# Will this change to a Trainium2 kernel pass its check?

The kernel runs 3 model parts in a row (pe, gru, lumina) on the 8 cores of one Trainium2 chip. It is written with Tile and Bass and kept as a source tree under src/, which a build step joins into one file. The check builds it, runs it in the instruction-level simulator with the race detector on, and compares the outputs with a reference. The source before the change passes.

## The change

~~~diff
--- a/src/common/banks.py
+++ b/src/common/banks.py
@@ -9,11 +9,13 @@
     ("max", (0, 1, 2, 3), "qkv", "att", ("tile", "q", "k")),
     ("score", (4, 5), "att", "att", ()),
     ("out", (6, 7), "att", "att", ()),
-    ("own", (2, 3), "wo", "wo", ()),
-    ("wo", (0, 1, 2, 3), "wo", "wo", ("own",)),
+    ("own", (2, 3), "att", "att", ("max",)),
+    ("wo", (0, 1, 2, 3), "wo", "wo", ()),
+    ("norm_b", (0, 1), "wo", "wo", ("wo",)),
+    ("wo_b", (6,), "wo", "wo", ()),
     ("norm", (4, 5), "wo", "wo", ()),
     ("mod", (7,), "wo", "up", ()),
-    ("warm_wo", (6,), "wo", "wo", ()),
+    ("warm_wo", (3,), "wo", "wo", ("wo",)),
     ("up", (0, 1, 2, 3, 6, 7, 4, 5), "up", "up", ("mod",)),
     ("down", (0, 1, 2, 3), "down", "down", ()),
     ("rows0", (4, 7), "gru_out", "gru_out", ()),
--- a/src/common/norm.py
+++ b/src/common/norm.py
@@ -16,7 +16,13 @@
     k.act.after(k.act, m)
     m = k.act.mark(nc.scalar.activation(out=rstd, in_=ln, func=ACT.Exp, scale=-0.5))
     return m
-def feature_norm(k, x, x_mark, parts, c, sq, ln, rstd, chunks, n, width, eps, banks, out, gain, bias, idle=None):
+def finish(steps):
+    while True:
+        try:
+            next(steps)
+        except StopIteration as end:
+            return end.value
+def feature_norm(k, x, x_mark, parts, c, sq, ln, rstd, chunks, n, width, eps, banks, out, gain, bias):
     nc, sb = k.nc, k.sb
     total = sums(k, parts, banks[0], n)
     mean = sb.bank(banks[0])[:, 0:n].unsqueeze(1).broadcast_to([P, chunks, n])
@@ -27,16 +33,13 @@
         centred[a] = k.dve.mark(
             nc.vector.scalar_tensor_tensor(out=c[:, a:b], in0=mean[:, a:b], scalar=-1.0 / width, in1=x[:, a:b], op0=ALU.mult, op1=ALU.add)
         )
-    if idle:
-        idle(0)
-    for a, b in ((0, half), (half, chunks)):
         k.act.after(k.dve, centred[a])
         m = k.act.mark(nc.scalar.activation(out=sq[:, a:b], in_=c[:, a:b], func=ACT.Square))
         squares += [(sq[:, i], k.act, m) for i in range(a, b)]
+    yield
     total = sums(k, squares, banks[1], n)
-    if idle:
-        idle(1)
     m = root(k, banks[1], n, total, width, eps, ln, rstd)
+    yield
     k.dve.after(k.act, m)
     k.dve.after(k.dve, centred[half])
     scaled = [k.dve.mark(nc.vector.tensor_mul(c[:, a:b], c[:, a:b], rstd.unsqueeze(1).broadcast_to([P, half, n]))) for a, b in ((0, half), (half, chunks))]
@@ -47,22 +50,23 @@
             last = affine(k, line, out[:, i], c[:, i], gain(i), bias(i))
         marks.append((line, last))
     return marks
-def short_norm(k, x_mark, x, xb, c, sq, ln, rstd, chunks, n, width, eps, banks, out, gain, bias, idle, follow):
+def short_norm(k, x_mark, x, xb, c, sq, ln, rstd, chunks, n, width, eps, banks, out, gain, bias, follow):
     nc, sb, half = k.nc, k.sb, chunks // 2
     wide = lambda column: column.unsqueeze(2).broadcast_to([P, column.shape[1], n])
     row = lambda ap, count=chunks: ap.unsqueeze(1).broadcast_to([P, count, n])
     total = sums(k, [(xb[:, i], k.dve, x_mark - 1) for i in range(chunks)], banks[0], n)
-    idle(0)
     k.dve.after(k.pe, total)
     k.dve.after(k.dve, x_mark)
     centred = k.dve.chain(nc.vector.scalar_tensor_tensor(out=c, in0=row(sb.bank(banks[0])[:, 0:n]), scalar=-1.0 / width, in1=x, op0=ALU.mult, op1=ALU.add))
     k.act.after(k.dve, centred)
     squared = k.act.mark(nc.scalar.activation(out=sq, in_=c, func=ACT.Square))
+    yield
     total = sums(k, [(sq[:, i], k.act, squared) for i in range(chunks)], banks[1], n)
-    idle(1)
     m = root(k, banks[1], n, total, width, eps, ln, rstd)
     k.dve.after(k.act, squared)
-    k.dve.chain(nc.vector.tensor_mul(c, c, wide(gain)))
+    gained = k.dve.mark(nc.vector.tensor_mul(c, c, wide(gain)))
+    yield
+    k.dve.after(k.dve, gained)
     k.dve.after(k.act, m)
     for i, part in enumerate((slice(0, half), slice(half, chunks))):
         k.dve.chain(nc.vector.tensor_mul(c[:, part], c[:, part], row(rstd, half)))
--- a/src/gru/layer.py
+++ b/src/gru/layer.py
@@ -6,7 +6,7 @@
     up = k.up_done
     for items, mark in ((load.input_weights(k), up[0]), (load.recurrent_weights(k), up[3]), (between, up[7]), (load.output_weights(k), up[7])):
         for key, out, in_ in items:
-            k.stream.push(key, out, in_, [(k.pe, mark)])
+            k.stream.push(key, out, in_, [(k.pe, mark), (k.dve, k.x2_moved)])
 def small_loads(k, free):
     batch = Batch(k.tc, "gru_small")
     for line, mark in free:
--- a/src/lumina/load.py
+++ b/src/lumina/load.py
@@ -9,9 +9,8 @@
     w, sb = k.ins["lumina_w_o"], k.sb
     return [("l_w_o0", sb.l_w_o[:, 0], w[0:128, :]), ("l_w_o1", sb.l_w_o[0:64, 1], w[128:192, :])]
 def mod_weights(k):
-    sb, src = k.sb, rows(k, "lumina_w_mod")
-    parts = ((sb.l_w_mod1, 768, 256), (sb.l_w_mod0, 0, 640), (sb.l_w_mod2, 640, 128), (sb.l_w_mod3, 1024, 128))
-    return [(f"l_mod{i}", dst[:, :, :], src[:, :, at : at + n]) for i, (dst, at, n) in enumerate(parts)]
+    src = rows(k, "lumina_w_mod")
+    return [(f"l_mod{i}", k.sb.l_w_mod[:, 4 * i : 4 * i + 4], src[:, 4 * i : 4 * i + 4]) for i in range(3)]
 def mlp_weights(k):
     sb, out = k.sb, []
     for key, dst, name in (("l_gate", sb.l_w_gate, "lumina_w_gate"), ("l_up", sb.l_w_up, "lumina_w_up")):
--- a/src/lumina/mod.py
+++ b/src/lumina/mod.py
@@ -16,13 +16,11 @@
     return k.pool.mark(nc.gpsimd.tensor_scalar_mul(sb.l_silu[:, :], sb.l_c0[:, :], 0.5))
 def chunk(k, j, silu):
     nc, sb = k.nc, k.sb
-    w, key, at = {5: (sb.l_w_mod2, "l_mod2", 0), 6: (sb.l_w_mod1, "l_mod0", 0), 7: (sb.l_w_mod1, "l_mod0", 1), 8: (sb.l_w_mod3, "l_mod3", 0)}.get(
-        j, (sb.l_w_mod0, "l_mod1", j)
-    )
     k.pe.after(k.pool, silu)
-    k.stream.wait(k.pe, key)
+    for i in range(3):
+        k.stream.wait(k.pe, f"l_mod{i}")
     for c in range(KC):
-        inst = nc.tensor.matmul(sb.bank(BANK)[:, j : j + 1], lhsT=w[:, c, at * P : (at + 1) * P], rhs=sb.l_silu[:, c : c + 1], start=(c == 0), stop=(c == KC - 1))
+        inst = nc.tensor.matmul(sb.bank(BANK)[:, j : j + 1], lhsT=sb.l_w_mod[:, c, j * P : (j + 1) * P], rhs=sb.l_silu[:, c : c + 1], start=(c == 0), stop=(c == KC - 1))
     return inst
 def columns(k, silu, blocks):
     for j in blocks:
--- a/src/lumina/output.py
+++ b/src/lumina/output.py
@@ -35,9 +35,13 @@
         chunks = slice(6 * half, 6 * half + 6)
         k.pool.after(k.dve, mark)
         k.x.gather(f"h2{'ab'[half]}", sb.l_h2all[:, :, chunks].rearrange("p r c t -> p r (c t)"), sb.l_h2[:, chunks].rearrange("p c t -> p (c t)"), (k.pool, "att1"))
-    norm.short_norm(
+    steps = norm.short_norm(
         k, x2_mark, sb.l_x2[:, :, :], sb.l_x2b[:, :, :], sb.l_c[:, :, :], sb.l_sq2[:, :, :], sb.l_rstd[:, 1], sb.l_rstd[:, 0], KC, OWN, WIDTH,
-        consts.eps(k, EPS), BANKS_NORM, sb.l_h2[:, :, :], sb.l_g2[:, :], mod.vector(k, SHIFT_M, 0, KC), lambda i: warm(k, BANK_SPARE, (4, 8)[i]), gather,
+        consts.eps(k, EPS), BANKS_NORM, sb.l_h2[:, :, :], sb.l_g2[:, :], mod.vector(k, SHIFT_M, 0, KC), gather,
     )
+    for count in (4, 8):
+        next(steps)
+        warm(k, BANK_SPARE, count)
+    norm.finish(steps)
     return x2_mark
 
--- a/src/lumina/plan.py
+++ b/src/lumina/plan.py
@@ -6,10 +6,7 @@
 ROWS = (
     ("l_w_qkv", W0, (P, 12, 576), BF, "down", "l_qkv"),
     ("l_w_o", W0 + 13824, (P, 2, 1536), BF, "down", "l_wo"),
-    ("l_w_mod0", A0 + 29184, (P, 12, 640), BF, "wo", "wo"),
-    ("l_w_mod3", A0 + 44544, (P, 12, 128), BF, "wo", "wo"),
-    ("l_w_mod1", 4096, (P, 12, 256), BF, "att", "wo"),
-    ("l_w_mod2", A0 + 20736, (P, 12, 128), BF, "wo", "wo"),
+    ("l_w_mod", W_DN + 32768, (P, 12, 1152), BF, "att", "wo"),
     ("l_w_gate", W0 + 47616, (P, 12, 512), BF, "gru", "l_ff"),
     ("l_w_up", W0 + 59904, (P, 12, 512), BF, "gru", "l_ff"),
     ("l_w_down", W0 + 72192, (P, 4, 1536), BF, "gru", "l_down"),
--- a/src/main.py
+++ b/src/main.py
@@ -17,7 +17,7 @@
         self.pool, self.sp = Line(tc, nc.gpsimd, "pool"), Line(tc, nc.sync, "sp")
         self.stream, self.x = Stream(tc, self.sp), Exchange(tc, nc)
         self.up_done, self.wo_done, self.down_done, self.cols, self.mod, self.norms, self.send_free = {}, 0, 0, 0, 0, None, 0
-        self.gains = 0
+        self.gains = self.x2_moved = 0
         self.sb = Arena(tc.nc, [*consts.ROWS, *vectors.ROWS, *pe_plan.ROWS, *gru_plan.ROWS, *lumina_plan.ROWS])
         consts.name_matrices(self.sb)
 def input_shard_spec():
--- a/src/pe/attention.py
+++ b/src/pe/attention.py
@@ -83,7 +83,7 @@
     k.pe.after(k.pool, p.blank)
     k.pe.after(k.act, n.copied[TILES - 1])
     return State(k)
-def run(k, p, s):
+def run(k, p, s, after_maxes):
     for i in (1, 2):
         p.turns[i, 1].hold(k.pe)
     for which in range(2):
@@ -104,6 +104,8 @@
             p.late[i]()
         while maxes and len(maxes) > beside - (i + 1) * beside / (len(units) - SPARE):
             maxes.pop(0)()
+            if not maxes:
+                after_maxes()
         if 2 <= i < len(units) + 2:
             job, t, tiles = units[i - 2]
             k.pe.after(k.dve, p.values[2])
--- a/src/pe/layer.py
+++ b/src/pe/layer.py
@@ -32,29 +32,25 @@
     k.pe.after(k.act, projected.tables)
     k.cols = vectors.turn(k, loads.late, project.BANK_SPARE)
     silu = mod.condition(k, (k.pool, k.cols))
-    attention.run(k, projected, s)
-    k.sp.after(k.pe, projected.last)
-    k.sp.after(k.pe, projected.turns[2, 0].turned)
-    k.sp.after(k.dve, projected.turns[2, 0].raw)
-    load.own_rows(k, loads.own)
-    for key, out, in_ in (*load.down_weights(k)[4:], *lumina_load.mod_weights(k)[:1]):
-        k.stream.push(key, out, in_)
-    mod_loads = lumina_load.mod_weights(k)
-    k.x.departed(k.sp, k.x.sent)
-    for (key, out, in_), free in zip(mod_loads[1:3], ((k.pe, s.weighed[2, 1, 9]), (k.dve, s.divided[2, 1]))):
-        k.stream.push(key, out, in_, [free])
-    x_mark = output.own_transposed(k, loads.own, (s.max_ring.read[s.max_ring.count - 1],) * 2)
-    k.stream.push(*mod_loads[3], [(k.dve, x_mark)])
-    warm(k, attention.BANKS_SCORE[1], 7)
-    def idle(i):
-        if i == 0:
-            k.pe.after(k.dve, s.divided[2, 1])
-            mod.columns(k, silu, (6, 7))
-            warm(k, banks.of("warm_wo"), 4)
-        else:
-            k.mod = mod.columns(k, silu, (0, 1, 2, 3, 4, 5, 8))
-            warm(k, banks.of("warm_wo"), 4)
-    h2 = output.run(k, x_mark, s, idle)
+    own = []
+    def after_maxes():
+        k.sp.after(k.pe, projected.last)
+        k.sp.after(k.pe, projected.turns[2, 0].turned)
+        k.sp.after(k.dve, projected.turns[2, 0].raw)
+        load.own_rows(k, loads.own)
+        for key, out, in_ in lumina_load.mod_weights(k):
+            k.stream.push(key, out, in_)
+        own.append(output.own_transposed(k, loads.own, s.max_ring.read[s.max_ring.count - 1]))
+    attention.run(k, projected, s, after_maxes)
+    for h in range(2):
+        k.pe.after(k.dve, s.divided[2, h])
+    def columns(*blocks):
+        def call():
+            k.mod = mod.columns(k, silu, blocks)
+        return call
+    h2 = output.run(k, own[0], (columns(0, 1, 2), columns(3, 4, 5), columns(6, 7, 8)))
+    for key, out, in_ in load.down_weights(k)[4:]:
+        k.stream.push(key, out, in_, [(k.pe, k.mod)])
     tables.use(k, tables.GELU)
     act, x2_mark = mlp.up(k, h2, (mod.BANK, mod.send(k, k.mod, h2)))
     tables.use(k, tables.GATES)
--- a/src/pe/mlp.py
+++ b/src/pe/mlp.py
@@ -23,7 +23,8 @@
             k.up_done[j // 4] = k.pe.n
     bias = sb.v_bdls[:, :].unsqueeze(2).broadcast_to([P, KC, OWN])
     k.dve.after(*ready[-1])
-    return act, k.dve.mark(nc.vector.tensor_tensor(out=sb.pe_x2[:, :, :], in0=sb.pe_x2[:, :, :], in1=bias, op=ALU.add))
+    k.x2_moved = k.dve.mark(nc.vector.tensor_tensor(out=sb.pe_x2[:, :, :], in0=sb.pe_x2e[:, :, :], in1=bias, op=ALU.add))
+    return act, k.x2_moved
 def down(k, act, x2_mark, follow):
     nc, sb = k.nc, k.sb
     y = {}
--- a/src/pe/output.py
+++ b/src/pe/output.py
@@ -1,49 +1,78 @@
 from src.common import banks, consts, norm, vectors
 from src.common.names import ALU, P
 from src.pe.config import EPS, KC, OWN, WIDTH
-BANKS, BANKS_OWN, BANKS_NORM = banks.of("wo"), banks.of("own"), banks.of("norm")
+BANKS, BANK_B, BANKS_OWN, BANKS_NORM, BANKS_NORM_B = (banks.of(name) for name in ("wo", "wo_b", "own", "norm", "norm_b"))
+A, B = slice(0, P), slice(P, OWN)
 def own_transposed(k, batch, free):
     nc, sb = k.nc, k.sb
     batch.done(k.pe)
+    k.pe.after(*free)
     for half in range(2):
         ps = sb.bank_bf(BANKS_OWN[half])[:, 0 : 4 * OWN].rearrange("p (k t) -> p k t", k=4)
-        k.pe.after(*free[half])
         for i in range(4):
             c = 4 * half + i
             nc.tensor.transpose(ps[:, i, 0:P], sb.pe_xo[:, 0, c * P : (c + 1) * P], sb.k_ident[:, :])
             inst = nc.tensor.transpose(ps[:, i, P:OWN], sb.pe_xo[0:32, 1, c * P : (c + 1) * P], sb.k_ident[0:32, 0:32])
         k.dve.after(k.pe, k.pe.mark(inst))
-        mark = k.dve.mark(nc.vector.tensor_copy(sb.pe_xT[:, 4 * half : 4 * half + 4], ps))
+        rows, bias = slice(4 * half, 4 * half + 4), sb.v_bols[:, 4 * half : 4 * half + 4].unsqueeze(2).broadcast_to([P, 4, OWN])
+        k.dve.after(k.pool, k.cols)
+        mark = k.dve.mark(nc.vector.tensor_tensor(out=sb.pe_x2e[:, rows], in0=ps, in1=bias, op=ALU.add))
     return mark
-def run(k, x_mark, attention, idle):
+def first_tokens(k, x_mark):
     nc, sb = k.nc, k.sb
-    bias = sb.v_bols[:, :].unsqueeze(2).broadcast_to([P, KC, OWN])
-    k.dve.after(k.dve, x_mark)
-    k.dve.after(k.pool, k.cols)
-    for h in range(2):
-        k.dve.after(k.pe, attention.weighed[2, h, 9])
-    added = k.dve.mark(nc.vector.tensor_tensor(out=sb.pe_x2[:, :, :], in0=sb.pe_xT[:, :, :], in1=bias, op=ALU.add))
-    for j in range(3):
+    for j in range(2):
         k.x.arrived(k.pe, f"mix{j}")
     for i in range(2):
         k.stream.wait(k.pe, f"w_o{i}")
     k.pe.after(k.dve, x_mark)
+    k.dve.after(k.dve, x_mark)
     read, parts = {}, []
     for m in range(KC):
-        ps = sb.bank(BANKS[m % 4])[:, 0:OWN]
+        ps = sb.bank(BANKS[m % 4])[:, 0:P]
         k.pe.after(k.dve, read.get(m - 4))
         for r in range(KC):
-            inst = nc.tensor.matmul(ps, lhsT=sb.w_o[:, r, m * P : (m + 1) * P], rhs=sb.pe_mixall[:, r], start=(r == 0), stop=(r == KC - 1))
+            inst = nc.tensor.matmul(ps, lhsT=sb.w_o[:, r, m * P : (m + 1) * P], rhs=sb.pe_mixall[:, r, A], start=(r == 0), stop=(r == KC - 1))
         k.dve.after(k.pe, k.pe.mark(inst))
-        k.dve.after(k.dve, added)
-        read[m] = k.dve.mark(
-            nc.vector.scalar_tensor_tensor(out=sb.pe_x2[:, m], in0=ps, scalar=vectors.col(k, "pe_ls_a", m), in1=sb.pe_x2[:, m], op0=ALU.mult, op1=ALU.add)
-        )
+        x = sb.pe_x2e[:, m, A]
+        read[m] = k.dve.mark(nc.vector.scalar_tensor_tensor(out=x, in0=ps, scalar=vectors.col(k, "pe_ls_a", m), in1=x, op0=ALU.mult, op1=ALU.add))
         k.act.after(k.dve, read[m])
-        parts.append((sb.pe_x2b[:, m], k.act, k.act.mark(nc.scalar.copy(sb.pe_x2b[:, m], sb.pe_x2[:, m]))))
-    k.wo_done = k.pe.n
-    return norm.feature_norm(
-        k, sb.pe_x2[:, :, :], read[KC - 1], parts, sb.pe_c[:, :, :], sb.pe_sq[:, :, :], sb.pe_rstd[:, 1], sb.pe_rstd[:, 0], KC, OWN, WIDTH,
-        consts.eps(k, EPS), BANKS_NORM, sb.pe_h2[:, :, :], lambda i: vectors.col(k, "pe_g_m", i), lambda i: vectors.col(k, "pe_b_m", i), idle,
+        parts.append((sb.pe_x2b[:, m, A], k.act, k.act.mark(nc.scalar.copy(sb.pe_x2b[:, m, A], x))))
+    return read[KC - 1], parts
+def last_tokens(k):
+    nc, sb = k.nc, k.sb
+    k.x.arrived(k.pe, "mix2")
+    n = OWN - P
+    ps = sb.bank(BANK_B)[:, 0 : KC * n].rearrange("p (m t) -> p m t", t=n)
+    for m in range(KC):
+        for r in range(KC):
+            w = sb.w_o[:, r, m * P : (m + 1) * P]
+            inst = nc.tensor.matmul(ps[:, m], lhsT=w, rhs=sb.pe_mixall[:, r, B], start=m + r == 0, stop=r == KC - 1, skip_group_check=True)
+    k.wo_done = k.pe.mark(inst)
+    k.dve.after(k.pe, k.wo_done)
+    x, t, scale = sb.pe_x2e[:, :, B], sb.pe_cb[:, :, :], vectors.col(k, "pe_ls_a", 0, KC).unsqueeze(2).broadcast_to([P, KC, n])
+    k.dve.chain(nc.vector.tensor_mul(t, ps, scale))
+    k.dve.mark(nc.vector.tensor_add(sb.pe_x2b[:, :, B], t, x))
+    return k.dve.mark(nc.vector.tensor_add(x, t, x))
+def run(k, x_mark, beside):
+    sb, eps = k.sb, consts.eps(k, EPS)
+    mark, parts = first_tokens(k, x_mark)
+    first = norm.feature_norm(
+        k, sb.pe_x2e[:, :, A], mark, parts, sb.pe_c[:, :, :], sb.pe_sq[:, :, A], sb.pe_rstd[:, 1, A], sb.pe_rstd[:, 0, A], KC, P, WIDTH,
+        eps, BANKS_NORM, sb.pe_h2[:, :, A], lambda i: vectors.col(k, "pe_g_m", i), lambda i: vectors.col(k, "pe_b_m", i),
     )
+    next(first)
+    beside[0]()
+    mark, ready = last_tokens(k), []
+    next(first)
+    last = norm.short_norm(
+        k, mark, sb.pe_x2e[:, :, B], sb.pe_x2b[:, :, B], sb.pe_cb[:, :, :], sb.pe_sq[:, :, B], sb.pe_rstd[:, 1, B], sb.pe_rstd[:, 0, B], KC, OWN - P,
+        WIDTH, eps, BANKS_NORM_B, sb.pe_h2[:, :, B], vectors.col(k, "pe_g_m", 0, KC), vectors.col(k, "pe_b_m", 0, KC), lambda i, m: ready.append((k.dve, m)),
+    )
+    next(last)
+    beside[1]()
+    next(last)
+    marks = norm.finish(first)
+    beside[2]()
+    norm.finish(last)
+    return [marks[0], marks[1], ready[-1]]
 
--- a/src/pe/plan.py
+++ b/src/pe/plan.py
@@ -7,7 +7,7 @@
     ("w_o", W_O, (P, 8, 1024), BF, "start", "wo"),
     ("w_up", W_UP, (P, 8, 8, 512), BF, "start", "up"),
     ("w_dn", W_DN, (P, DN_HEAD, 1024), BF, "start", "down"),
-    ("w_dn_tail", W_DN + DN_HEAD * 2048, (P, 32 - DN_HEAD, 1024), BF, "att", "down"),
+    ("w_dn_tail", W_DN + DN_HEAD * 2048, (P, 32 - DN_HEAD, 1024), BF, "up", "down"),
     ("pe_x", X_TILES, (P, 10, 1024), BF, "start", "qkv"),
     ("pe_hT", A0, (P, 8, 1280), BF, "start", "qkv"),
     ("pe_hn", W_DN + 32768, (P, 4, 1024), BF, "start", "qkv"),
@@ -32,10 +32,11 @@
     ("pe_rl", A0 + 22720, (P, 512), F32, "att", "att"),
     ("pe_mix", A0 + 24768, (P, 8, 160), BF, "att", "wo"),
     ("pe_xo", A0 + 44544, (P, 2, 1024), BF, "att", "att"),
-    ("pe_xT", A0 + 52224, (P, 8, 160), BF, "att", "wo"),
-    ("pe_x2", A0, (P, 8, 160), F32, "wo", "down"),
+    ("pe_x2e", W_QKV, (P, 8, 160), F32, "att", "up"),
+    ("pe_x2", A0, (P, 8, 160), F32, "up", "down"),
     ("pe_x2b", A0 + 5120, (P, 8, 160), BF, "wo", "wo"),
-    ("pe_c", A0 + 7680, (P, 8, 160), F32, "wo", "wo"),
+    ("pe_c", A0 + 7680, (P, 8, 128), F32, "wo", "wo"),
+    ("pe_cb", A0 + 11776, (P, 8, 32), F32, "wo", "wo"),
     ("pe_sq", A0 + 12800, (P, 8, 160), BF, "wo", "wo"),
     ("pe_h2", A0 + 15360, (P, 8, 160), BF, "wo", "up"),
     ("pe_rstd", A0 + 17920, (P, 2, 160), F32, "wo", "wo"),
~~~

## Review

This call opens pe/plan.py; which tiles lie around W_QKV, A0 and W_DN + 32768?

~~~text
$ cat -n src/pe/plan.py | sed -n '1,45p'
1	from src.common.names import BF, F32, P
2	W_QKV, W_O, W_UP, W_DN, A0 = 4096, 10240, 26624, 92160, 157696
3	X_TILES = W_DN + 45056
4	DN_HEAD = 16
5	ROWS = (
6	    ("w_qkv", W_QKV, (P, 3, 8, P), BF, "start", "qkv"),
7	    ("w_o", W_O, (P, 8, 1024), BF, "start", "wo"),
8	    ("w_up", W_UP, (P, 8, 8, 512), BF, "start", "up"),
9	    ("w_dn", W_DN, (P, DN_HEAD, 1024), BF, "start", "down"),
10	    ("w_dn_tail", W_DN + DN_HEAD * 2048, (P, 32 - DN_HEAD, 1024), BF, "att", "down"),
11	    ("pe_x", X_TILES, (P, 10, 1024), BF, "start", "qkv"),
12	    ("pe_hT", A0, (P, 8, 1280), BF, "start", "qkv"),
13	    ("pe_hn", W_DN + 32768, (P, 4, 1024), BF, "start", "qkv"),
14	    ("pe_qb", A0 + 20736, (P, 2, 2, 512), BF, "start", "qkv"),
15	    ("pe_t1", A0 + 26624, (P, 2, 512), BF, "start", "qkv"),
16	    ("pe_t2", W_DN + 40960, (P, 2, 512), BF, "start", "qkv"),
17	    ("pe_cvb", A0 + 28672, (P, P), F32, "start", "qkv"),
18	    ("pe_qa", A0 + 29184, (P, 2, 1280), BF, "start", "att"),
19	    ("pe_ka", A0 + 34304, (P, 2, 1280), BF, "start", "att"),
20	    ("pe_va", A0 + 39424, (P, 10, 256), BF, "start", "att"),
21	    ("pe_cosT", A0 + 44544, (P, 1280), BF, "start", "qkv"),
22	    ("pe_sinT", A0 + 47104, (P, 1280), BF, "start", "qkv"),
23	    ("pe_mixall", A0 + 49664, (P, 8, 160), BF, "start", "wo"),
24	    ("v_bqkv", A0 + 53504, (1, 3, P), BF, "start", "qkv"),
25	    ("pe_angn", A0 + 52224, (P, 2, 10, 32), BF, "start", "qkv"),
26	    ("pe_angx", W_DN + 43008, (P, 8, 2, 32, 2), BF, "start", "qkv"),
27	    ("pe_PT0", A0, (P, 10, 512), BF, "att", "att"),
28	    ("pe_PT1", A0 + 10240, (P, 10, 512), BF, "att", "att"),
29	    ("pe_m2", A0 + 20480, (P, 2, 4, 2), F32, "att", "att"),
30	    ("pe_m1", A0 + 20608, (P, 2, 4), BF, "att", "att"),
31	    ("pe_ln", A0 + 20672, (P, 512), F32, "att", "att"),
32	    ("pe_rl", A0 + 22720, (P, 512), F32, "att", "att"),
33	    ("pe_mix", A0 + 24768, (P, 8, 160), BF, "att", "wo"),
34	    ("pe_xo", A0 + 44544, (P, 2, 1024), BF, "att", "att"),
35	    ("pe_xT", A0 + 52224, (P, 8, 160), BF, "att", "wo"),
36	    ("pe_x2", A0, (P, 8, 160), F32, "wo", "down"),
37	    ("pe_x2b", A0 + 5120, (P, 8, 160), BF, "wo", "wo"),
38	    ("pe_c", A0 + 7680, (P, 8, 160), F32, "wo", "wo"),
39	    ("pe_sq", A0 + 12800, (P, 8, 160), BF, "wo", "wo"),
40	    ("pe_h2", A0 + 15360, (P, 8, 160), BF, "wo", "up"),
41	    ("pe_rstd", A0 + 17920, (P, 2, 160), F32, "wo", "wo"),
42	    ("pe_hid", A0 + 29184, (P, 32, 160), BF, "up", "down"),
43	    ("pe_y0", A0 + 19200, (P, 8, 160), BF, "down", "l_att"),
44	    ("pe_y0n", A0 + 21760, (P, 2, 1024), BF, "down", "l_qkv"),
45	)
~~~

This call opens lumina/plan.py; where does l_w_mod now start and end, and which lumina tiles share its bytes?

~~~text
$ cat -n src/lumina/plan.py | sed -n '1,77p'
1	from src.common.names import BF, F32, P
2	from src.pe.plan import A0, W_DN
3	W0 = 68608
4	V0 = 4096
5	L0, L1 = A0, A0 + 29184 + 18048
6	ROWS = (
7	    ("l_w_qkv", W0, (P, 12, 576), BF, "down", "l_qkv"),
8	    ("l_w_o", W0 + 13824, (P, 2, 1536), BF, "down", "l_wo"),
9	    ("l_w_mod0", A0 + 29184, (P, 12, 640), BF, "wo", "wo"),
10	    ("l_w_mod3", A0 + 44544, (P, 12, 128), BF, "wo", "wo"),
11	    ("l_w_mod1", 4096, (P, 12, 256), BF, "att", "wo"),
12	    ("l_w_mod2", A0 + 20736, (P, 12, 128), BF, "wo", "wo"),
13	    ("l_w_gate", W0 + 47616, (P, 12, 512), BF, "gru", "l_ff"),
14	    ("l_w_up", W0 + 59904, (P, 12, 512), BF, "gru", "l_ff"),
15	    ("l_w_down", W0 + 72192, (P, 4, 1536), BF, "gru", "l_down"),
16	    ("l_silu", 3264, (P, 12), BF, "start", "wo"),
17	    ("l_modown", 3296, (P, 9), F32, "start", "gru"),
18	    ("l_mod", 3360, (P, 8, 9), F32, "start", "end"),
19	    ("l_g1", 3648, (P, 12), F32, "start", "end"),
20	    ("l_g2", 3712, (P, 12), F32, "start", "end"),
21	    ("l_th", 3776, (P, 12), F32, "start", "gru"),
22	    ("l_c0", 3872, (P, 12), F32, "start", "gru"),
23	    ("l_nT", L0 + 1536, (P, 6, 32), BF, "l_in", "l_in"),
24	    ("l_cx", L0 + 1920, (P, 6, 32), F32, "l_in", "l_in"),
25	    ("l_sqx", L0 + 2688, (P, 6, 32), BF, "l_in", "l_in"),
26	    ("l_rx", L0 + 3072, (P, 2, 32), F32, "l_in", "l_in"),
27	    ("l_nall", L0 + 7680, (P, 8, 6, 32), BF, "up", "l_qkv"),
28	    ("l_sh", 3936, (P, 12), BF, "start", "end"),
29	    ("l_brow", W0 + 22272, (P, 576), BF, "gru", "l_qkv"),
30	    ("l_f0", L0 + 5120, (P, 576), F32, "gru", "l_in"),
31	    ("l_f1", L0 + 10752, (P, 576), F32, "gru", "l_in"),
32	    ("l_f2", L0 + 13056, (P, 576), F32, "gru", "l_in"),
33	    ("l_f3", L0 + 15360, (P, 576), F32, "gru", "l_in"),
34	    ("l_f4", L0 + 52480, (P, 576), F32, "gru", "l_in"),
35	    ("l_f5", W0 + 19968, (P, 576), F32, "gru", "l_in"),
36	    ("l_xT", L1, (P, 6, 32), BF, "l_in", "l_wo"),
37	    ("l_angx", W0 + 84480, (P, 8, 2, 32, 2), BF, "gru", "l_in"),
38	    ("l_angn", L0 + 7424, (P, 2, 2, 32), BF, "up", "l_in"),
39	    ("l_cosT", W0 + 86784, (P, 256), BF, "gru", "l_qkv"),
40	    ("l_sinT", W0 + 87296, (P, 256), BF, "gru", "l_qkv"),
41	    ("l_recv", V0, (P, 8, 384), BF, "l_in", "l_down"),
42	    ("l_h2all", V0 + 6144, (P, 8, 12, 32), BF, "l_in", "l_ff"),
43	    ("l_sq", V0 + 18432, (P, 3, 256), BF, "l_qkv", "l_qkv"),
44	    ("l_rs", V0 + 19968, (P, 3, 256), F32, "l_qkv", "l_qkv"),
45	    ("l_ln", V0 + 23040, (P, 3, 256), F32, "l_qkv", "l_qkv"),
46	    ("l_qg", V0 + 26112, (P, 3, 256), BF, "l_qkv", "l_qkv"),
47	    ("l_t1", V0 + 27648, (P, 3, 256), BF, "l_qkv", "l_qkv"),
48	    ("l_t2", V0 + 29184, (P, 3, 256), BF, "l_qkv", "l_qkv"),
49	    ("l_qa", W_DN + 19456, (P, 3, 256), BF, "gru", "l_att"),
50	    ("l_ka", W_DN + 20992, (P, 3, 256), BF, "gru", "l_att"),
51	    ("l_va", W_DN + 22528, (P, 2, 3, 128), BF, "gru", "l_att"),
52	    ("l_PT", V0 + 35328, (P, 3, 2, 256), BF, "l_att", "l_att"),
53	    ("l_lnr", V0 + 38400, (P, 2, 256), F32, "l_att", "l_att"),
54	    ("l_rl", V0 + 40448, (P, 2, 256), F32, "l_att", "l_att"),
55	    ("l_m2", V0 + 42496, (P, 6), BF, "l_att", "l_att"),
56	    ("l_mix", V0 + 42528, (P, 2, 256), BF, "l_in", "l_wo"),
57	    ("l_send", V0 + 43552, (P, 8, 12, 32), BF, "l_wo", "l_down"),
58	    ("l_x2", V0 + 18432, (P, 12, 32), F32, "l_wo", "l_down"),
59	    ("l_x2b", V0 + 19968, (P, 12, 32), BF, "l_wo", "l_wo"),
60	    ("l_c", V0 + 20736, (P, 12, 32), F32, "l_wo", "l_wo"),
61	    ("l_sq2", V0 + 22272, (P, 12, 32), BF, "l_wo", "l_wo"),
62	    ("l_rstd", V0 + 23040, (P, 2, 32), F32, "l_wo", "l_wo"),
63	    ("l_h2", V0 + 23296, (P, 12, 32), BF, "l_wo", "l_wo"),
64	    ("l_hid", V0 + 24064, (P, 4, 256), BF, "l_ff", "l_down"),
65	    ("l_sg", V0 + 26112, (P, 2, 256), F32, "l_ff", "l_ff"),
66	    ("l_c2", V0 + 28160, (P, 12, 32), F32, "l_down", "l_down"),
67	    ("l_y", V0 + 29696, (P, 12, 32), BF, "l_down", "end"),
68	    ("l_yn", V0 + 30464, (32, 1536), BF, "l_down", "end"),
69	)
70	AFTER_TRUNK = ("l_recv", "l_h2all", "l_PT", "l_lnr", "l_rl", "l_m2", "l_send", "l_x2", "l_x2b", "l_c", "l_sq2", "l_rstd", "l_h2", "l_hid", "l_sg", "l_c2", "l_y", "l_yn", "g_yT")
71	def trunk_use(rows):
72	    return [row[0] for row in rows if row[0] not in AFTER_TRUNK]
73	HEADS_USE = ("k_mats", "k_minus", "pe_y0", "g_hT", "g_w_o", "g_b_o", "g_yT", "l_qa", "l_ka", "l_va", "l_m2", "l_PT", "l_lnr", "l_rl", "l_mix", "l_w_o", "l_send", "l_recv")
74	MIDDLE_USE = ("k_mats", "k_eps", "g_yT", "g_y1", "l_mod", "l_g2", "l_recv", "l_x2", "l_xT", "l_x2b", "l_c", "l_sq2", "l_rstd", "l_h2", "l_h2all")
75	TAIL_USE = (
76	    "k_mats", "l_mod", "l_recv", "l_x2", "l_h2all", "l_w_gate", "l_w_up", "l_w_down", "l_sg", "l_hid", "l_send", "l_c2", "l_y", "l_yn",
77	)
~~~

In pe/plan.py and lumina/plan.py, l_w_mod spans 124928 to 152576 (12 x 1152 x 2 = 27648 bytes), over pe_hn, pe_t2, pe_angx and part of pe_x. pe_xo at A0 + 44544 lies over pe_cosT. Hazard one: those readers must end before the early loads. This call opens pe/layer.py; in what order do the loads, attention, own rows and output run, and which waits did the old layer put before the loads?

~~~text
$ cat -n src/pe/layer.py | sed -n '1,68p'
1	from src.common import banks, consts, tables, vectors
2	from src.common.lines import Batch
3	from src.common.warm import warm
4	from src.gru import layer as gru_layer
5	from src.lumina import layer as lumina_layer
6	from src.lumina import load as lumina_load
7	from src.lumina import mod
8	from src.pe import attention, first, load, mlp, output, project
9	from src.pe.config import TILES
10	class Loads:
11	    def __init__(self, k):
12	        tc = k.tc
13	        self.early, self.late, self.consts, self.qkv = (Batch(tc, n) for n in ("early", "late", "consts", "qkv"))
14	        self.angles, self.own = Batch(tc, "angles"), Batch(tc, "own")
15	        self.x = [Batch(tc, f"x{t}") for t in range(TILES)]
16	def start(k):
17	    loads = Loads(k)
18	    load.x_and_weights(k, loads.x, loads.qkv)
19	    consts.load(k, loads.consts)
20	    tables.use(k, tables.GATES)
21	    vectors.load_early(k, loads.early)
22	    load.angles(k, loads.angles)
23	    vectors.load_late(k, loads.late)
24	    return loads
25	def run(k):
26	    nc, sb = k.nc, k.sb
27	    loads = start(k)
28	    loads.x[TILES - 1].done(k.sp)
29	    for key, out, in_ in (*load.output_weights(k), *load.up_weights(k), *load.down_weights(k)[:4]):
30	        k.stream.push(key, out, in_)
31	    projected, s = first.run(k, loads)
32	    k.pe.after(k.act, projected.tables)
33	    k.cols = vectors.turn(k, loads.late, project.BANK_SPARE)
34	    silu = mod.condition(k, (k.pool, k.cols))
35	    attention.run(k, projected, s)
36	    k.sp.after(k.pe, projected.last)
37	    k.sp.after(k.pe, projected.turns[2, 0].turned)
38	    k.sp.after(k.dve, projected.turns[2, 0].raw)
39	    load.own_rows(k, loads.own)
40	    for key, out, in_ in (*load.down_weights(k)[4:], *lumina_load.mod_weights(k)[:1]):
41	        k.stream.push(key, out, in_)
42	    mod_loads = lumina_load.mod_weights(k)
43	    k.x.departed(k.sp, k.x.sent)
44	    for (key, out, in_), free in zip(mod_loads[1:3], ((k.pe, s.weighed[2, 1, 9]), (k.dve, s.divided[2, 1]))):
45	        k.stream.push(key, out, in_, [free])
46	    x_mark = output.own_transposed(k, loads.own, (s.max_ring.read[s.max_ring.count - 1],) * 2)
47	    k.stream.push(*mod_loads[3], [(k.dve, x_mark)])
48	    warm(k, attention.BANKS_SCORE[1], 7)
49	    def idle(i):
50	        if i == 0:
51	            k.pe.after(k.dve, s.divided[2, 1])
52	            mod.columns(k, silu, (6, 7))
53	            warm(k, banks.of("warm_wo"), 4)
54	        else:
55	            k.mod = mod.columns(k, silu, (0, 1, 2, 3, 4, 5, 8))
56	            warm(k, banks.of("warm_wo"), 4)
57	    h2 = output.run(k, x_mark, s, idle)
58	    tables.use(k, tables.GELU)
59	    act, x2_mark = mlp.up(k, h2, (mod.BANK, mod.send(k, k.mod, h2)))
60	    tables.use(k, tables.GATES)
61	    for line in (k.act, k.dve):
62	        k.x.departed(line, k.x.sent)
63	    gru_layer.prefetch(k, lumina_load.projection_weights(k))
64	    lumina_layer.prefetch_early(k)
65	    k.gains = mod.gains(k)
66	    entry = gru_layer.Entry(k, gru_layer.small_loads(k, [(k.pe, k.wo_done)]))
67	    angles = lumina_layer.Angles(k)
68	    return mlp.down(k, act, x2_mark, entry.chunk), entry, angles
~~~

Hazard two: the old layer waited on k.x.departed on sp after pushing l_mod0 and before its other three mod loads, and the change drops that wait. This call opens pe/attention.py; where does the call after the last max stand, and which engine waits precede it?

~~~text
$ cat -n src/pe/attention.py | sed -n '1,80p'
1	from src.common import banks, softmax, tables
2	from src.common.names import AXIS, P
3	from src.pe.config import CHUNKS, SCALE, TILES
4	PIECES = ((0, 512), (512, 768))
5	BANKS_MAX, BANKS_SCORE, BANKS_OUT, BANKS_EARLY = banks.of("max")[::2], banks.of("score"), banks.of("out"), banks.of("tile")
6	JOBS = [(j, h) for j in range(len(CHUNKS)) for h in range(2)]
7	SPARE = 9
8	EARLY = 2
9	LATER = (1, 3)
10	class State:
11	    def __init__(self, k):
12	        self.max_ring, self.score_ring = softmax.Pass(BANKS_MAX), softmax.Pass(BANKS_SCORE)
13	        self.early_ring = softmax.Pass(BANKS_EARLY)
14	        self.rows, self.scored, self.weighed, self.inverse, self.divided = {}, {}, {}, {}, {}
15	        self.first, self.maxes, row = [], [], None
16	        for i, job in enumerate(JOBS):
17	            first, second, finish = max_units(k, self, job, self.early_ring if i < EARLY else self.max_ring)
18	            self.first += first if i < EARLY else []
19	            units = second if i < EARLY else first + second
20	            self.maxes += [units[0], *([row] if row else []), *units[1:]]
21	            row = finish
22	        self.maxes.append(row)
23	    def early(self, k, count):
24	        for _ in range(count):
25	            self.first.pop(0)()
26	def max_units(k, s, job, ring):
27	    sb, nc = k.sb, k.nc
28	    j, h = job
29	    _, _, t0, n, _, _ = CHUNKS[j]
30	    tiles = n // P
31	    m, marks = sb.pe_m1[:, h, 0:tiles], []
32	    def unit(t, i):
33	        k0, width = PIECES[i]
34	        softmax.max_unit(k, (ring, s.max_ring)[i], sb.pe_qa[:, h, t0 + t * P : t0 + (t + 1) * P], sb.pe_ka[:, h], k0, width, sb.pe_m2[:, h, t, i : i + 1])
35	        if (t, i) == (tiles - 1, 1):
36	            k.dve.after(*s.max_ring.read[s.max_ring.count - 1])
37	            marks.append(k.dve.mark(nc.vector.reduce_max(out=m, in_=sb.pe_m2[:, h, 0:tiles], axis=AXIS.X)))
38	    def finish():
39	        s.rows[job] = softmax.max_rows(k, m, marks[0], tiles, s.max_ring, sb.pe_qa[64:65, h, t0 : t0 + n], k.dve)
40	    return [lambda t=t: unit(t, 0) for t in range(tiles)], [lambda t=t: unit(t, 1) for t in range(tiles)], finish
41	def units_of(job):
42	    tiles = 512 // CHUNKS[job[0]][3]
43	    return [(job, t, tiles) for t in range(0, TILES, tiles)]
44	def score(k, s, job, t, tiles):
45	    sb, (j, h) = k.sb, job
46	    _, _, t0, n, _, _ = CHUNKS[j]
47	    probs = (sb.pe_PT0, sb.pe_PT1)[h]
48	    if t == 0:
49	        k.pe.after(k.dve, s.rows[job])
50	    free = (k.pe, s.weighed.get((j - 1, h, t + tiles - 1)))
51	    keys = [sb.pe_ka[:, h, u * P : (u + 1) * P] for u in range(t, t + tiles)]
52	    s.scored[job, t] = softmax.score_unit(k, s.score_ring, sb.pe_qa[:, h, t0 : t0 + n], keys, n, SCALE, probs[:, t : t + tiles, 0:n], free)
53	def value(k, s, job, t, tiles):
54	    sb, (j, h) = k.sb, job
55	    n = CHUNKS[j][3]
56	    probs = (sb.pe_PT0, sb.pe_PT1)[h]
57	    if t == 0:
58	        k.pe.after(k.dve, s.divided.get((j - 1, h)))
59	    for u in range(t, t + tiles):
60	        s.weighed[j, h, u] = softmax.value_unit(k, sb.bank(BANKS_OUT[h])[:, 0:n], sb.pe_va[:, u, h * P : h * P + P], probs[:, u, 0:n], s.scored[job, t], u == 0, u == TILES - 1)
61	def invert(k, s, job):
62	    sb, (j, h) = k.sb, job
63	    n = CHUNKS[j][3]
64	    mine, sums = softmax.halves(h == 1)
65	    k.act.after(k.pe, s.weighed[j, h, TILES - 1])
66	    k.act.after(k.dve, s.divided.get((j - 1, h)))
67	    k.act.chain(softmax.log(k, sb.pe_ln[mine, 0:n], sb.bank(BANKS_OUT[h])[sums, 0:n]))
68	    s.inverse[job] = k.act.mark(softmax.inverse(k, sb.pe_rl[mine, 0:n], sb.pe_ln[mine, 0:n]))
69	def divide(k, s, job):
70	    sb, (j, h) = k.sb, job
71	    _, _, _, n, each, own = CHUNKS[j]
72	    mine = softmax.halves(h == 1)[0]
73	    src = sb.bank(BANKS_OUT[h])[mine, 0:n].rearrange("p (c w) -> p c w", w=each)
74	    rec = sb.pe_rl[mine, 0:n].rearrange("p (c w) -> p c w", w=each)
75	    k.dve.after(k.act, s.inverse[job])
76	    s.divided[job] = k.dve.mark(k.nc.vector.tensor_mul(sb.pe_mix[mine, :, own : own + each], src, rec))
77	    if h == 1:
78	        k.pool.after(k.dve, s.divided[job])
79	        k.x.scatter(f"mix{j}", sb.pe_mixall[:, :, own : own + each], sb.pe_mix[:, :, own : own + each])
80	def begin(k, p, n):
~~~

Hazard three: output.run, through first_tokens, last_tokens and the norms, writes pe_x2b, pe_c, pe_sq, pe_h2 over pe_PT0, pe_PT1 while attention's waits were removed with the old added line. This call opens the end of pe/attention.py; in which order do the last max, scores, values and divides run?

~~~text
$ cat -n src/pe/attention.py | sed -n '80,116p'
80	def begin(k, p, n):
81	    for which in range(2):
82	        p.turns[0, which].hold(k.pe)
83	    k.pe.after(k.pool, p.blank)
84	    k.pe.after(k.act, n.copied[TILES - 1])
85	    return State(k)
86	def run(k, p, s):
87	    for i in (1, 2):
88	        p.turns[i, 1].hold(k.pe)
89	    for which in range(2):
90	        k.pe.after(k.act, p.raw[2, which])
91	    k.pe.after(*s.early_ring.read[s.early_ring.count - 1])
92	    tables.use(k, tables.ATTENTION)
93	    maxes = s.maxes
94	    units = [unit for job in JOBS for unit in units_of(job)]
95	    later = {}
96	    for call in p.beside:
97	        maxes.pop(0)()
98	        call()
99	    beside = len(maxes)
100	    for i in range(len(units) + 2 + LATER[-1]):
101	        if i < len(units):
102	            score(k, s, *units[i])
103	        if i in p.late:
104	            p.late[i]()
105	        while maxes and len(maxes) > beside - (i + 1) * beside / (len(units) - SPARE):
106	            maxes.pop(0)()
107	        if 2 <= i < len(units) + 2:
108	            job, t, tiles = units[i - 2]
109	            k.pe.after(k.dve, p.values[2])
110	            value(k, s, job, t, tiles)
111	            if t + tiles == TILES:
112	                later[i + LATER[0]] = lambda job=job: invert(k, s, job)
113	                later[i + LATER[1]] = lambda job=job: divide(k, s, job)
114	        if i in later:
115	            later[i]()
116	    return s
~~~

Hazard four: the max pass's reads of banks 2 and 3 have to be done before the own transposes overwrite them. This call opens softmax.py; how does the ring record its readers and writers, and do max_rows use the ring too?

~~~text
$ cat -n src/common/softmax.py | sed -n '1,52p'
1	from src.common.names import ACT, AXIS, P
2	class Pass:
3	    def __init__(self, banks):
4	        self.banks, self.count, self.written, self.read = banks, 0, {}, {}
5	    def take(self, k):
6	        u = self.count
7	        self.count += 1
8	        if u >= len(self.banks):
9	            k.pe.after(*self.read[u - len(self.banks)])
10	        return u, self.banks[u % len(self.banks)]
11	def max_unit(k, ring, q, keys, k0, n, out):
12	    nc = k.nc
13	    u, bank = ring.take(k)
14	    ps = k.sb.bank(bank, -(-n // 512))
15	    for at in range(0, n, 512):
16	        m = min(512, n - at)
17	        inst = nc.tensor.matmul(ps[:, at : at + m], lhsT=q, rhs=keys[:, k0 + at : k0 + at + m], start=True, stop=True)
18	    ring.written[u] = k.pe.mark(inst)
19	    k.dve.after(k.pe, ring.written[u])
20	    ring.read[u] = (k.dve, k.dve.mark(nc.vector.reduce_max(out=out, in_=ps[:, 0:n], axis=AXIS.X)))
21	def max_rows(k, m, mark, count, ring, q_row, copier):
22	    nc = k.nc
23	    u, bank = ring.take(k)
24	    ps = k.sb.bank(bank)[64:65, 0 : count * P]
25	    k.pe.after(k.dve, mark)
26	    for i in range(count):
27	        inst = nc.tensor.matmul(ps[:, i * P : (i + 1) * P], lhsT=m[:, i : i + 1], rhs=k.sb.k_minus[:, :], start=True, stop=True)
28	    ring.written[u] = k.pe.mark(inst)
29	    copier.after(k.pe, ring.written[u])
30	    copy = nc.scalar.copy if copier is k.act else nc.vector.tensor_copy
31	    ring.read[u] = (copier, copier.mark(copy(q_row, ps)))
32	    return ring.read[u][1]
33	def score_unit(k, ring, q, keys, n, scale, probs, probs_free):
34	    nc = k.nc
35	    u, bank = ring.take(k)
36	    ps = k.sb.bank(bank)[:, 0 : len(keys) * n].rearrange("p (t n) -> p t n", n=n)
37	    for t, tile in enumerate(keys):
38	        inst = nc.tensor.matmul(ps[:, t], lhsT=tile, rhs=q, start=True, stop=True)
39	    ring.written[u] = k.pe.mark(inst)
40	    k.act.after(k.pe, ring.written[u])
41	    k.act.after(*probs_free)
42	    ring.read[u] = (k.act, k.act.mark(nc.scalar.activation(out=probs, in_=ps, func=ACT.Exp, scale=scale)))
43	    return ring.read[u][1]
44	def value_unit(k, out, values, probs, probs_mark, first, last):
45	    k.pe.after(k.act, probs_mark)
46	    return k.pe.mark(k.nc.tensor.matmul(out, lhsT=values, rhs=probs, start=first, stop=last))
47	def halves(odd):
48	    return (slice(64, 128), slice(0, 64)) if odd else (slice(0, 64), slice(64, 128))
49	def log(k, out, sums):
50	    return k.nc.scalar.activation(out=out, in_=sums, func=ACT.Ln)
51	def inverse(k, out, logs):
52	    return k.nc.scalar.activation(out=out, in_=logs, func=ACT.Exp, scale=-1.0)
~~~

max_ring reads recorded in softmax.py are on dve (copier k.dve), so its last mark covers earlier ones by engine order. This call opens norm.py; how do sums, root and the norms wait, and what do they leave unordered?

~~~text
$ cat -n src/common/norm.py | sed -n '1,69p'
1	from src.common.names import ACT, ALU, P
2	def affine(k, line, out, x, scale, shift):
3	    if line is k.act:
4	        return line.mark(k.nc.scalar.activation(out=out, in_=x, func=ACT.Identity, scale=scale, bias=shift))
5	    return line.mark(k.nc.vector.tensor_scalar(out=out, in0=x, scalar1=scale, scalar2=shift, op0=ALU.mult, op1=ALU.add))
6	def sums(k, parts, bank, n):
7	    ps = k.sb.bank(bank)[:, 0:n]
8	    for i, (part, line, mark) in enumerate(parts):
9	        k.pe.after(line, mark)
10	        inst = k.nc.tensor.matmul(ps, lhsT=k.sb.k_ones[:, :], rhs=part, start=(i == 0), stop=(i == len(parts) - 1))
11	    return k.pe.mark(inst)
12	def root(k, bank, n, mark, width, eps, ln, rstd):
13	    nc = k.nc
14	    k.act.after(k.pe, mark)
15	    m = k.act.mark(nc.scalar.activation(out=ln, in_=k.sb.bank(bank)[:, 0:n], func=ACT.Ln, scale=1.0 / width, bias=eps))
16	    k.act.after(k.act, m)
17	    m = k.act.mark(nc.scalar.activation(out=rstd, in_=ln, func=ACT.Exp, scale=-0.5))
18	    return m
19	def feature_norm(k, x, x_mark, parts, c, sq, ln, rstd, chunks, n, width, eps, banks, out, gain, bias, idle=None):
20	    nc, sb = k.nc, k.sb
21	    total = sums(k, parts, banks[0], n)
22	    mean = sb.bank(banks[0])[:, 0:n].unsqueeze(1).broadcast_to([P, chunks, n])
23	    k.dve.after(k.pe, total)
24	    k.dve.after(k.dve, x_mark)
25	    half, squares, centred = chunks // 2, [], {}
26	    for a, b in ((0, half), (half, chunks)):
27	        centred[a] = k.dve.mark(
28	            nc.vector.scalar_tensor_tensor(out=c[:, a:b], in0=mean[:, a:b], scalar=-1.0 / width, in1=x[:, a:b], op0=ALU.mult, op1=ALU.add)
29	        )
30	    if idle:
31	        idle(0)
32	    for a, b in ((0, half), (half, chunks)):
33	        k.act.after(k.dve, centred[a])
34	        m = k.act.mark(nc.scalar.activation(out=sq[:, a:b], in_=c[:, a:b], func=ACT.Square))
35	        squares += [(sq[:, i], k.act, m) for i in range(a, b)]
36	    total = sums(k, squares, banks[1], n)
37	    if idle:
38	        idle(1)
39	    m = root(k, banks[1], n, total, width, eps, ln, rstd)
40	    k.dve.after(k.act, m)
41	    k.dve.after(k.dve, centred[half])
42	    scaled = [k.dve.mark(nc.vector.tensor_mul(c[:, a:b], c[:, a:b], rstd.unsqueeze(1).broadcast_to([P, half, n]))) for a, b in ((0, half), (half, chunks))]
43	    marks = []
44	    for line, rows, m in ((k.act, range(half), scaled[0]), (k.dve, range(half, chunks), scaled[1])):
45	        line.after(k.dve, m)
46	        for i in rows:
47	            last = affine(k, line, out[:, i], c[:, i], gain(i), bias(i))
48	        marks.append((line, last))
49	    return marks
50	def short_norm(k, x_mark, x, xb, c, sq, ln, rstd, chunks, n, width, eps, banks, out, gain, bias, idle, follow):
51	    nc, sb, half = k.nc, k.sb, chunks // 2
52	    wide = lambda column: column.unsqueeze(2).broadcast_to([P, column.shape[1], n])
53	    row = lambda ap, count=chunks: ap.unsqueeze(1).broadcast_to([P, count, n])
54	    total = sums(k, [(xb[:, i], k.dve, x_mark - 1) for i in range(chunks)], banks[0], n)
55	    idle(0)
56	    k.dve.after(k.pe, total)
57	    k.dve.after(k.dve, x_mark)
58	    centred = k.dve.chain(nc.vector.scalar_tensor_tensor(out=c, in0=row(sb.bank(banks[0])[:, 0:n]), scalar=-1.0 / width, in1=x, op0=ALU.mult, op1=ALU.add))
59	    k.act.after(k.dve, centred)
60	    squared = k.act.mark(nc.scalar.activation(out=sq, in_=c, func=ACT.Square))
61	    total = sums(k, [(sq[:, i], k.act, squared) for i in range(chunks)], banks[1], n)
62	    idle(1)
63	    m = root(k, banks[1], n, total, width, eps, ln, rstd)
64	    k.dve.after(k.act, squared)
65	    k.dve.chain(nc.vector.tensor_mul(c, c, wide(gain)))
66	    k.dve.after(k.act, m)
67	    for i, part in enumerate((slice(0, half), slice(half, chunks))):
68	        k.dve.chain(nc.vector.tensor_mul(c[:, part], c[:, part], row(rstd, half)))
69	        follow(i, k.dve.mark(nc.vector.tensor_add(out[:, part], c[:, part], wide(bias[:, part]))))
~~~

Hazard five: h2 now comes as three marks and not two, and output.run keeps only the last of the two that short_norm hands to follow. This call opens pe/mlp.py; how does the up pass wait on the list ready before it reads pe_h2 and overwrites the banks?

~~~text
$ cat -n src/pe/mlp.py | sed -n '1,64p'
1	from src.common import banks, vectors
2	from src.common.names import ACT, ALU, P
3	from src.pe.config import HIDDEN, KC, OWN
4	from src.pe.plan import DN_HEAD
5	HC = HIDDEN // P
6	BANKS, BANKS_DOWN, BANKS_ROWS = banks.of("up"), banks.of("down"), banks.of("rows0")
7	def up(k, ready, busy):
8	    nc, sb = k.nc, k.sb
9	    act = {}
10	    for line, mark in ready:
11	        k.pe.after(line, mark)
12	    for j in range(HC):
13	        ps = sb.bank(BANKS[j % 8])[:, 0:OWN]
14	        if j % 4 == 0:
15	            k.stream.wait(k.pe, f"w_up{j // 4}")
16	        k.pe.after(k.act, act.get(j - 8))
17	        k.pe.after(k.dve, busy[1] if BANKS[j % 8] == busy[0] else None)
18	        for c in range(KC):
19	            inst = nc.tensor.matmul(ps, lhsT=sb.w_up[:, j // 4, c, (j % 4) * P : (j % 4 + 1) * P], rhs=sb.pe_h2[:, c], start=(c == 0), stop=(c == KC - 1))
20	        k.act.after(k.pe, k.pe.mark(inst))
21	        act[j] = k.act.mark(nc.scalar.activation(out=sb.pe_hid[:, j], in_=ps, func=ACT.Gelu_apprx_tanh, bias=vectors.col(k, "pe_b_up", j), scale=1.0))
22	        if j % 4 == 3:
23	            k.up_done[j // 4] = k.pe.n
24	    bias = sb.v_bdls[:, :].unsqueeze(2).broadcast_to([P, KC, OWN])
25	    k.dve.after(*ready[-1])
26	    return act, k.dve.mark(nc.vector.tensor_tensor(out=sb.pe_x2[:, :, :], in0=sb.pe_x2[:, :, :], in1=bias, op=ALU.add))
27	def down(k, act, x2_mark, follow):
28	    nc, sb = k.nc, k.sb
29	    y = {}
30	    for m in range(KC):
31	        ps = sb.bank(BANKS_DOWN[m % 4])[:, 0:OWN]
32	        k.pe.after(k.act, act[24 + m % 4])
33	        k.pe.after(k.dve, y.get(m - 4))
34	        for j in range(HC):
35	            if m == 0:
36	                k.pe.after(k.act, act[j])
37	                if j % 4 == 0:
38	                    k.stream.wait(k.pe, f"w_dn{j // 4}")
39	            w = sb.w_dn[:, j] if j < DN_HEAD else sb.w_dn_tail[:, j - DN_HEAD]
40	            inst = nc.tensor.matmul(ps, lhsT=w[:, m * P : (m + 1) * P], rhs=sb.pe_hid[:, j], start=(j == 0), stop=(j == HC - 1))
41	        k.dve.after(k.pe, k.pe.mark(inst))
42	        k.dve.after(k.dve, x2_mark)
43	        y[m] = k.dve.mark(
44	            nc.vector.scalar_tensor_tensor(out=sb.pe_y0[:, m], in0=ps, scalar=vectors.col(k, "pe_ls_m", m), in1=sb.pe_x2[:, m], op0=ALU.mult, op1=ALU.add)
45	        )
46	        follow(m, y[m])
47	    k.down_done = k.pe.n
48	    return y
49	class RowsOf:
50	    def __init__(self, k, y):
51	        self.k, self.y = k, y
52	        self.a, self.b = k.sb.bank_bf(BANKS_ROWS[0]), k.sb.bank_bf(BANKS_ROWS[1])[0:32]
53	    def turn(self, chunks):
54	        k, sb = self.k, self.k.sb
55	        for m in chunks:
56	            k.pe.after(k.dve, self.y[m])
57	            k.nc.tensor.transpose(self.a[:, m * P : (m + 1) * P], sb.pe_y0[:, m, 0:P], sb.k_ident[:, :])
58	            inst = k.nc.tensor.transpose(self.b[:, m * P : (m + 1) * P], sb.pe_y0[:, m, P:OWN], sb.k_ident[:, :])
59	        self.turned = k.pe.mark(inst)
60	    def copy(self):
61	        k, sb = self.k, self.k.sb
62	        k.act.after(k.pe, self.turned)
63	        wide = k.act.mark(k.nc.scalar.copy(sb.pe_y0n[:, 0], self.a))
64	        return wide, k.act.mark(k.nc.scalar.copy(sb.pe_y0n[0:32, 1], self.b))
~~~

Hazard six: the mod columns now run in three groups on bank 7 from one weight tile. This call opens lumina/mod.py; what does columns return, and what does send wait for?

~~~text
$ cat -n src/lumina/mod.py | sed -n '1,44p'
1	from src.common import banks, vectors
2	from src.common.names import ACT, P
3	from src.lumina.config import GAIN_A, GAIN_M, KC, SHIFT_A
4	BANK = banks.of("mod")
5	def vector(k, which, c=0, count=1):
6	    at = KC * which + c
7	    return k.sb.l_mod[:, :, :].rearrange("p r j -> p (r j)")[:, at : at + count]
8	def condition(k, cols):
9	    nc, sb = k.nc, k.sb
10	    cond = vectors.col(k, "lumina_cond", 0, KC)
11	    k.act.after(*cols)
12	    k.pool.after(*cols)
13	    k.pool.after(k.act, k.act.mark(nc.scalar.activation(out=sb.l_th[:, :], in_=cond, func=ACT.Tanh, scale=0.5)))
14	    k.pool.chain(nc.gpsimd.tensor_mul(sb.l_c0[:, :], sb.l_th[:, :], cond))
15	    k.pool.chain(nc.gpsimd.tensor_add(sb.l_c0[:, :], sb.l_c0[:, :], cond))
16	    return k.pool.mark(nc.gpsimd.tensor_scalar_mul(sb.l_silu[:, :], sb.l_c0[:, :], 0.5))
17	def chunk(k, j, silu):
18	    nc, sb = k.nc, k.sb
19	    w, key, at = {5: (sb.l_w_mod2, "l_mod2", 0), 6: (sb.l_w_mod1, "l_mod0", 0), 7: (sb.l_w_mod1, "l_mod0", 1), 8: (sb.l_w_mod3, "l_mod3", 0)}.get(
20	        j, (sb.l_w_mod0, "l_mod1", j)
21	    )
22	    k.pe.after(k.pool, silu)
23	    k.stream.wait(k.pe, key)
24	    for c in range(KC):
25	        inst = nc.tensor.matmul(sb.bank(BANK)[:, j : j + 1], lhsT=w[:, c, at * P : (at + 1) * P], rhs=sb.l_silu[:, c : c + 1], start=(c == 0), stop=(c == KC - 1))
26	    return inst
27	def columns(k, silu, blocks):
28	    for j in blocks:
29	        inst = chunk(k, j, silu)
30	    return k.pe.mark(inst)
31	def send(k, mark, past):
32	    for line, m in past:
33	        k.pool.after(line, m)
34	    nc, sb = k.nc, k.sb
35	    k.dve.after(k.pe, mark)
36	    k.pool.after(k.dve, read := k.dve.mark(nc.vector.tensor_add(sb.l_modown[:, :], sb.bank(BANK)[:, 0:9], vectors.col(k, "lumina_b_mod", 0, 9))))
37	    k.x.gather("mod", sb.l_mod[:, :, :], sb.l_modown[:, :])
38	    return read
39	def gains(k):
40	    nc, sb = k.nc, k.sb
41	    k.x.arrived(k.dve, "mod")
42	    nc.vector.tensor_copy(sb.l_sh[:, :], vector(k, SHIFT_A, 0, KC))
43	    nc.vector.tensor_scalar_add(sb.l_g1[:, :], vector(k, GAIN_A, 0, KC), 1.0)
44	    return k.dve.mark(nc.vector.tensor_scalar_add(sb.l_g2[:, :], vector(k, GAIN_M, 0, KC), 1.0))
~~~

mod.columns returns a pe mark. Hazard seven: last_tokens sets start on its first matmul alone, with skip_group_check, for eight column groups of one bank. This call searches the docs; what does start do to the rest of a PSUM bank?

~~~text
$ grep -rnE 'skip_group_check|zero region|pending.zero|start=' docs
(library or docs, not printed)
~~~

02-psum.md lines 156 to 157 allow start on only the first matmul issued in a bank and its 32-partition quadrants, where the groups use disjoint columns and skip_group_check is set; the column groups of last_tokens are disjoint and set it. Back to hazard one: this call opens first.py; where are projected.last, late, beside and values set, and at which places do they run relative to the last max of the attention loop?

~~~text
$ cat -n src/pe/first.py | sed -n '60,139p'
60	    f.turn(0)
61	    f.stats(2)
62	    f.scale(1)
63	    f.turn(1)
64	    f.stats(3)
65	    f.bias()
66	    f.scale(2)
67	    f.turn(2)
68	    f.stats(4)
69	    f.scale(3)
70	    f.gain()
71	    f.turn(3)
72	    f.scale(4)
73	    f.stats(5)
74	    f.spread(0, 0, 1)
75	    f.stats(6)
76	    f.spread(0, 2, 3)
77	    warm(k, project.BANK_SPARE, 3)
78	    f.ready(0)
79	    f.product(0, 1)
80	    f.turn(4)
81	    f.product(0, 0)
82	    f.scale(5)
83	    f.turn(5)
84	    f.table(0)
85	    f.stats(7)
86	    f.spread(1, 0, 1)
87	    f.scale(6)
88	    f.turn(6)
89	    f.value_product(0, 0, 1)
90	    f.stats(8)
91	    f.spread(1, 2, 3)
92	    f.scale(7)
93	    f.turn(7)
94	    f.value_product(0, 2, 3)
95	    f.angled(0, 1)
96	    f.angled(0, 0)
97	    f.stats(9)
98	    f.scale(8)
99	    f.summed(0, 1)
100	    f.summed(0, 0, k.dve)
101	    f.table(1)
102	    f.spread(2, 0, 1, 2, 3)
103	    f.blank(8, 9)
104	    f.ready(1)
105	    f.product(1, 1)
106	    f.turn(8)
107	    f.scale(9)
108	    f.turn(9)
109	    f.angled(1, 1)
110	    f.product(1, 0)
111	    s = attention.begin(k, f.p, f.n)
112	    s.early(k, 2)
113	    f.summed(1, 1)
114	    f.table(2)
115	    f.ready(2)
116	    f.product(2, 1)
117	    f.angled(1, 0)
118	    s.early(k, 2)
119	    f.values(0)
120	    f.summed(1, 0)
121	    f.product(2, 0)
122	    f.angled(2, 1)
123	    s.early(k, 1)
124	    f.summed(2, 1)
125	    s.early(k, 1)
126	    f.value_product(1, 0, 1)
127	    s.early(k, 2)
128	    f.value_product(1, 2, 3)
129	    f.values(1)
130	    p = f.p
131	    k.norms, p.tables = f.n, f.tables[2]
132	    def value_product():
133	        f.value_product(2, 0, 1)
134	        p.last = f.marks[2]
135	    def queries():
136	        f.angled(2, 0)
137	        k.pe.after(k.pool, k.cols)
138	        f.summed(2, 0, bank=project.BANK_SPARE)
139	    none = lambda: None
~~~

first.py lines 132 to 138 set p.last and the last query turn inside closures. This call reads the end of first.py; at which indexes of the attention loop do those closures run?

~~~text
$ cat -n src/pe/first.py | sed -n '136,142p'
136	        f.angled(2, 0)
137	        k.pe.after(k.pool, k.cols)
138	        f.summed(2, 0, bank=project.BANK_SPARE)
139	    none = lambda: None
140	    p.beside = (none, none, none, value_product, none, lambda: f.values(2))
141	    p.late = {0: queries}
142	    return p, s
~~~

first.py puts value_product before the attention loop and queries at its index 0, both before the last max, so the marks that sp waits for before the early loads exist by then. l_angn at A0 + 7424 overlies pe_x2b; the wait of Angles was not read, so that overlay stays open. One question for the check is whether this open point, or the strided split of tokens, raises a race.

## Verdict

1. The change splits the output projection into tokens 0-127 and 128-159, moves own rows and mod weights into attention, and moves tiles.
2. l_w_mod (124928 to 152576) lies over pe_x, pe_hn, pe_t2 and pe_angx. The old tail loads had the same three sp waits (pe/layer.py 36-38); value_product and queries (first.py 132-141) run before the last max.
3. The tail loads now wait on k.mod, a pe mark (mod.py 27-30).
4. pe_x2e lies over w_qkv; dve waits for a pe transpose behind the projections. The gru pushes wait on x2_moved.
5. Banks 2 and 3: pe waits for the last max_ring read, a dve mark (softmax.py 20, 31). Banks 6 and 7: pe waits for both divides. Banks 0 and 1: the x2b marks follow the dve reads.
6. One start for bank 6: 02-psum.md 156-157 permit it for groups on disjoint columns, with start on only the first matmul issued in the bank and its quadrants and skip_group_check set, as here.
7. short_norm waits x_mark - 1, which is the pe_x2b add; pe_cb is chained.
8. The up pass waits on all three marks in ready; the last follows the second root.
9. small_loads waits on wo_done, the mark after the last pe_mixall read. The departed wait on sp is dropped; act and dve keep theirs (layer.py 61-62).
10. Open: the wait of Angles over pe_x2b, and how exactly the detector compares strided slices. The first weighs little, since pool waits on h2 in mod.send. The likely result is a pass.

Forecast: passes.

## The check

~~~text
tile_stack_pe_gru_lumina.py: 47 modules, 2133 lines
Relative error of output 0 in the simulator: 2.944e-03
Relative error of output 1 in the simulator: 4.073e-03
Relative error of output 2 in the simulator: 4.555e-03
1 passed
~~~

## What the pass rests on

The check passed with relative errors of 2.944e-03, 4.073e-03 and 4.555e-03, so the open points raised no race. This patch takes the wait on k.mod off the four tail loads. Does that wait alone keep w_dn_tail from l_w_mod while its weights load and PE reads them?

The wait of sp for the pe mark k.mod orders the tail loads of w_down behind the last matmul that reads l_w_mod, and so behind the arrival of all three mod loads. Both tiles begin at 124928. Without it, sp can send w_dn4 after only the load six places earlier (stream.py lines 10 and 11), which is not a mod load, while l_mod0 may be in flight and PE has not read the weights. The kernel should fail on these shared bytes.

~~~diff
--- a/src/pe/layer.py
+++ b/src/pe/layer.py
@@ -50,7 +50,7 @@
         return call
     h2 = output.run(k, own[0], (columns(0, 1, 2), columns(3, 4, 5), columns(6, 7, 8)))
     for key, out, in_ in load.down_weights(k)[4:]:
-        k.stream.push(key, out, in_, [(k.pe, k.mod)])
+        k.stream.push(key, out, in_)
     tables.use(k, tables.GELU)
     act, x2_mark = mlp.up(k, h2, (mod.BANK, mod.send(k, k.mod, h2)))
     tables.use(k, tables.GATES)
~~~

The run fails with a RaceCondition from the race detector: a DMA write of w_dn_tail is unordered with the load of l_w_mod or with the PE matmuls that read l_w_mod.

~~~text
tile_stack_pe_gru_lumina.py: 47 modules, 2133 lines
E   concourse.bass_interp.WorkerRaceCondition: Worker process crashed during simulation: 1 (exit code 1), 2 (exit code 1), 3 (exit code 1), 4 (exit code 1), 5 (exit code 1), 6 (exit code 1), 7 (exit code 1), 8 (exit code 1)
E   Worker 1 raised bass_rust.RaceCondition: Single-core race (core 0)
E   WRITE(timed_kernel/w_dn_tail_121) without proper synchronization with prior op WRITE(timed_kernel/l_w_mod_178) that updates stream_2 to 48, but this WRITE only waited on stream_2 >= 32. Both are SDMA packets (numbered per (queue, engine) ring, over the whole run, in the order their producers registered them): prior is packets on HWDGE queue of SP (qSPDynamicHW) engines 0,1,2,3,4,5,6,7,8,9,10,11,12,13,14,15 (#46 on engine 0); current is packets on HWDGE queue of SP (qSPDynamicHW) engines 0,1,2,3,4,5,6,7,8,9,10,11,12,13,14,15 (#49 on engine 0): same ring (engine 0), but no packet from #46 up to (not including) #49 carries DMB or WB, and a bit on the later packet itself orders nothing before it. Remedy: DMB or WB on the earlier packet (or one between them) if the producer can set it, else wait the earlier DMA's semaphore before issuing the later one.
E   Prior Instruction I-1361 :  SP DMACopy wait:S[stream_2]>=32 out=[dt.bfloat16@timed_kernel/l_w_mod_178_set:[[13824, 128], [1152, 4], [1, 1152]]] in=[dt.bfloat16@lumina_w_mod_set:[[1152, 128], [147456, 4], [1, 1152]]] queue=qSPDynamicHW mode=Copy oob_is_err=True cce_op=AluOpType.bypass single_packet=False ant_dge_precooked=True  update:S[stream_2]+=16 layer=timed_kernel
E   Current Instruction I-1865 :  SP DMACopy wait:S[stream_5]>=32 out=[dt.bfloat16@timed_kernel/w_dn_tail_121_set:[[16384, 128], [1024, 4], [1, 1024]]] in=[dt.bfloat16@pe_w_down_set+2097152:[[1024, 128], [131072, 4], [1, 1024]]] queue=qSPDynamicHW mode=Copy oob_is_err=True cce_op=AluOpType.bypass single_packet=False ant_dge_precooked=True  update:S[stream_5]+=16 layer=timed_kernel
E   Prior WRITE AP: PhysicalAccessPattern(ap=[[13824, 128], [1152, 4], [1, 1152]], offset=0, dtype=dt.bfloat16, dynamic_ap_info=None, memref='timed_kernel/l_w_mod_178', memsetref='timed_kernel/l_w_mod_178_set', shape_register=None, bass_ap=None)
E   Current WRITE AP: PhysicalAccessPattern(ap=[[16384, 128], [1024, 4], [1, 1024]], offset=0, dtype=dt.bfloat16, dynamic_ap_info=None, memref='timed_kernel/w_dn_tail_121', memsetref='timed_kernel/w_dn_tail_121_set', shape_register=None, bass_ap=None)
E   Shadow view of prior WRITE:618
E   Shadow view of current WRITE:649
E   Prior Instruction Traceback:
E     File "test_sim_stack_pe_gru_lumina.py", line 1161, in test_tile_stack_pe_gru_lumina
E       _rtest()
E     File "test_sim_stack_pe_gru_lumina.py", line 867, in test_tile_stack_pe_gru_lumina
E       _ret = tile_stack_pe_gru_lumina_kernel(tc, ins, outs)
E     File "src/main.py:36, in tile_stack_pe_gru_lumina_kernel
E       schedule__run(k)
E     File "src/schedule.py:15, in schedule__run
E       schedule__stages(k)
E     File "src/schedule.py:21, in schedule__stages
E       y, entry, angles = pe_layer__run(k)
E     File "src/pe/layer.py:44, in pe_layer__run
E       pe_attention__run(k, projected, s, after_maxes)
E     File "src/pe/attention.py:108, in pe_attention__run
E       after_maxes()
E     File "src/pe/layer.py:42, in after_maxes
E       k.stream.push(key, out, in_)
E     File "src/common/stream.py:14, in push
E       self.sp.e.dma_start(out=out, in_=in_).then_inc(self.sems[lane], 16)
E   Current Instruction Traceback:
E     File "test_sim_stack_pe_gru_lumina.py", line 1161, in test_tile_stack_pe_gru_lumina
E       _rtest()
E     File "test_sim_stack_pe_gru_lumina.py", line 867, in test_tile_stack_pe_gru_lumina
E       _ret = tile_stack_pe_gru_lumina_kernel(tc, ins, outs)
E     File "src/main.py:36, in tile_stack_pe_gru_lumina_kernel
E       schedule__run(k)
E     File "src/schedule.py:15, in schedule__run
E       schedule__stages(k)
E     File "src/schedule.py:21, in schedule__stages
E       y, entry, angles = pe_layer__run(k)
E     File "src/pe/layer.py:53, in pe_layer__run
...
E     File "src/common/stream.py:14, in push
E       self.sp.e.dma_start(out=out, in_=in_).then_inc(self.sems[lane], 16)
E   caused by RuntimeError: in instruction I-1865: OpDebugInfo(OpDebugInfoData { op_name: None, tensorizer_id: None, filename: Some("tile_stack_pe_gru_lumina.py"), lineno: Some(119), bass_funcname: Some("common_stream__Stream.push"), kernel_name: Some("test_tile_stack_pe_gru_lumina:timed_kernel"), 
E   (The other workers' errors are in this exception's `raised`, and on stderr.)
1 failed
~~~

## Why

In the changed src/pe/layer.py, the four w_dn_tail loads wait for k.mod, PE's mark on the last group of mod matmuls. PE waits for l_mod0, l_mod1 and l_mod2 before them, so the mark orders the tail loads behind the l_w_mod loads as well as the reads. Both tiles begin at W_DN + 32768. Without this wait, worker 1 raised RaceCondition: a w_dn_tail write unordered with the l_w_mod write that updates stream_2 to 48. That run names two writes, so it isolates neither the order against PE's reads nor the change's other waits. Before the change w_dn_tail shared no bytes with the mod tiles and the check passed; with shared bytes it passed while the tail loads waited for k.mod, and failed without that wait.

Read before the verdict: src/pe/plan.py:1-45, src/lumina/plan.py:1-77, src/pe/layer.py:1-68, src/pe/attention.py:1-80, src/pe/attention.py:80-116, src/common/softmax.py:1-52, src/common/norm.py:1-69, src/pe/mlp.py:1-64, src/lumina/mod.py:1-44, src/pe/first.py:60-139, src/pe/first.py:136-142.
